# Will this change to a Trainium2 kernel pass its check?

The kernel runs 3 model parts in a row (jina, sd15, granite350) on the 8 cores of one Trainium2 chip. It is written with Tile and Bass and kept as a source tree under src/, which a build step joins into one file. The check builds it, runs it in the instruction-level simulator with the race detector on, and compares the outputs with a reference. The source before the change passes.

## The change

~~~diff
--- a/src/common/consts.py
+++ b/src/common/consts.py
@@ -9,27 +9,27 @@
     c = SimpleNamespace()
     c.eye, c.ones = r.place("eye", [128, 128]), r.place("ones", [128, 128])
     c.ramp = r.place("ramp", [128, 128], F32)
-    c.sign = r.place("sign", [128, 1], F32)
-    c.sign_row, c.own_row = r.place("sign_row", [1, 1], F32), r.place("own_row", [1, 4])
+    c.shift = r.place("shift", [128, 2], F32)
+    c.shift_row, c.own_row = r.place("shift_row", [1, 2], F32), r.place("own_row", [1, 5])
     c.eps = {e: r.place(f"eps{e}", [128, 1], F32) for e in (1e-05, 1e-06)}
     c.raw = [r.place(f"vec_raw{i}", [128, 128]) for i in range(2)]
     c.vec = [r.place(f"vec{i}", [128, 128], F32) for i in range(2)]
     return c
 def load_own(k):
     c = k.const
-    sign = k.nc.inline_tensor(np.array([[1.0], [-1.0]], np.float32), name="sign_table")
+    shift = k.nc.inline_tensor(np.array([[0.0, 1.0], [-1.0, 0.0]], np.float32), name="parity_table")
     k.stream.load("load_own", [
-        (c.sign_row, c.sign_row[:], sign[bass.ds(k.parity, 1), :]), (c.own_row, c.own_row[:, 0:3], k.ins["jina_slope"][:].unsqueeze(0)),
+        (c.shift_row, c.shift_row[:], shift[bass.ds(k.parity, 1), :]), (c.own_row, c.own_row[:, 0:3], k.ins["jina_slope"][:].unsqueeze(0)),
     ])
 def spread_own(k, bank):
     c, slope = k.const, k.jina.slope
-    with Section(k, "own", c.sign_row, c.own_row, c.ones, c.sign, slope, bank) as s:
-        d = s.dve(k.dve.tensor_copy(out=c.own_row[:, 3:4], in_=c.sign_row[:]))
+    with Section(k, "own", c.shift_row, c.own_row, c.ones, c.shift, slope, bank) as s:
+        d = s.dve(k.dve.tensor_copy(out=c.own_row[:, 3:5], in_=c.shift_row[:]))
         k.pe.wait_ge(s.DVE, d)
-        n = s.pe(k.pe.matmul(bank[:, 0:4], lhsT=c.ones[0:1, :], rhs=c.own_row[:], start=True, stop=True))
+        n = s.pe(k.pe.matmul(bank[:, 0:5], lhsT=c.ones[0:1, :], rhs=c.own_row[:], start=True, stop=True))
         k.dve.wait_ge(s.PE, n)
         s.dve(k.dve.tensor_scalar(out=slope[:], in0=bank[:, 0:3], scalar1=-1.0, scalar2=None, op0=ALU.mult))
-        s.dve(k.dve.tensor_copy(out=c.sign[:], in_=bank[:, 3:4]))
+        s.dve(k.dve.tensor_copy(out=c.shift[:], in_=bank[:, 3:5]))
 def make(k):
     c = k.const
     with Section(k, "consts", *c.eps.values()) as s:
--- a/src/jina/attend.py
+++ b/src/jina/attend.py
@@ -4,12 +4,12 @@
 from src.common.section import Section
 ACT, ALU = mybir.ActivationFunctionType, mybir.AluOpType
 def gaps(k):
-    t = k.jina
-    with Section(k, "j_gaps", t.gap, k.const.sign) as s:
+    t, shift = k.jina, k.const.shift
+    with Section(k, "j_gaps", t.gap, shift) as s:
         n = s.pool(k.pool.iota(t.gap[:], [[0, 2], [2, 640]], base=-512, channel_multiplier=-2, allow_small_or_imprecise_dtypes=True))
         k.act.wait_ge(s.POOL, n)
-        s.act(k.act.activation(out=t.gap[:, 0, :], in_=t.gap[:, 0, :], func=ACT.Abs))
-        s.act(k.act.activation(out=t.gap[:, 1, :], in_=t.gap[:, 1, :], func=ACT.Abs, bias=k.const.sign[:]))
+        for i in range(2):
+            s.act(k.act.activation(out=t.gap[:, i, :], in_=t.gap[:, i, :], func=ACT.Abs, bias=shift[:, i : i + 1]))
 def biases(k):
     t = k.jina
     with Section(k, "j_bias", t.gap, t.slope, *t.bias) as s:
--- a/src/jina/load.py
+++ b/src/jina/load.py
@@ -8,9 +8,7 @@
 def positions(k):
     t = k.jina
     x = k.ins["jina_x"][:, :].rearrange("(s p two) f -> two s p f", two=2, p=128)
-    mine, other = (x[bass.ds(at, 1)][0] for at in (k.parity, k.sp.snap(1 - k.parity)))
-    slots = [(t.x[i], t.x[i][:], (mine if i < 3 else other)[i % 3]) for i in range(6)]
-    k.stream.load("j_load_x", slots)
+    k.stream.load("j_load_x", [(t.x[i], t.x[i][:], x[i // 3, i % 3]) for i in range(6)])
 def others(k):
     t = k.jina
     k.stream.load("j_load_wqv", [_weight(k, t.wq, "q"), _weight(k, t.wv, "v")])
--- a/src/jina/qkv.py
+++ b/src/jina/qkv.py
@@ -1,4 +1,4 @@
-from concourse import mybir
+from concourse import bass, mybir
 from src.common import mm, vectors
 from src.common.section import Section
 ACT, ALU = mybir.ActivationFunctionType, mybir.AluOpType
@@ -9,10 +9,10 @@
 def keys(k):
     t = k.jina
     with Section(k, "j_keys", t.x_t, t.wk, k.ps.P0) as s:
-        s.pe(_features(k, k.ps.P0, t.wk, 0, 128, 768))
+        s.pe(_keys(k, k.ps.P0, 0, 128))
 def project(k):
     t, ps = k.jina, k.ps
-    used = (t.x_t, t.wq, t.wk, t.wv, t.k_ab, t.k_c, t.q_ab, t.q_c, t.v, k.const.vec[0], ps.P0, ps.P1, ps.b4, ps.b5, ps.b6, ps.b7)
+    used = (t.x_t, t.wq, t.wk, t.k_ab, t.k_c, t.q_ab, t.q_c, k.const.vec[0], ps.P0, ps.P1, ps.b4, ps.b5)
     with Section(k, "j_qkv", *used) as s:
         _project(k, s)
 def _turn(k, s):
@@ -31,32 +31,37 @@
         else:
             k.dve.wait_ge(s.PE, n)
             free.append((s.DVE, s.dve(k.dve.tensor_copy(out=dst, in_=src))))
-def _features(k, ps, w, lo, hi, n):
+def _keys(k, ps, lo, hi):
     t = k.jina
-    for a in range(0, n, 512):
-        b = min(n, a + 512)
-        last = mm.acc(k, ps[0 : hi - lo, a:b], ((w[:, f, lo:hi], t.x_t[:, f, a:b]) for f in range(6)))
+    for a, b in ((0, 512), (512, 768)):
+        last = mm.acc(k, ps[0 : hi - lo, a:b], ((t.wk[:, f, lo:hi], t.x_t[:, f, a:b]) for f in range(6)))
     return last
+def _queries(k, ps, lo, hi):
+    t = k.jina
+    mine = bass.ds(k.pe_parity * 384, 384)
+    return mm.acc(k, ps[0 : hi - lo, 0:384], ((t.wq[:, f, lo:hi], t.x_t[:, f, mine]) for f in range(6)))
 def _project(k, s):
     t, ps = k.jina, k.ps
     col = lambda name, i, rows: vectors.column(k, name, i, rows)
     s.dve(k.dve.tensor_scalar(out=t.k_ab[:], in0=ps.P0[:, 0:768], scalar1=col("jina_b_k", 0, 128), scalar2=None, op0=ALU.add))
-    n = s.pe(_features(k, ps.b4, t.wq, 0, 128, 384))
+    n = s.pe(_queries(k, ps.b4, 0, 128))
     k.dve.wait_ge(s.PE, n)
-    q = s.dve(k.dve.tensor_scalar(out=t.q_ab[:], in0=ps.b4[:, 0:384], scalar1=col("jina_b_q", 0, 128), scalar2=0.125, op0=ALU.add, op1=ALU.mult))
-    n = s.pe(_features(k, ps.P1, t.wk, 128, 192, 768))
+    s.dve(k.dve.tensor_scalar(out=t.q_ab[:], in0=ps.b4[:, 0:384], scalar1=col("jina_b_q", 0, 128), scalar2=0.125, op0=ALU.add, op1=ALU.mult))
+    n = s.pe(_keys(k, ps.P1, 128, 192))
     k.act.wait_ge(s.PE, n)
     s.act(k.act.activation(out=t.k_c[:], in_=ps.P1[0:64, 0:768], func=ACT.Identity, bias=col("jina_b_k", 1, 64)))
-    n = s.pe(_features(k, ps.b5, t.wq, 128, 192, 384))
+    n = s.pe(_queries(k, ps.b5, 128, 192))
     k.dve.wait_ge(s.PE, n)
     s.dve(k.dve.tensor_scalar(out=t.q_c[:], in0=ps.b5[0:64, 0:384], scalar1=col("jina_b_q", 1, 64), scalar2=0.125, op0=ALU.add, op1=ALU.mult))
-    for i, bank in enumerate((ps.b6, ps.b7, ps.b4)):
-        if bank is ps.b4:
-            k.pe.wait_ge(s.DVE, q)
-        for j in range(2):
-            block = slice(128 * (2 * i + j), 128 * (2 * i + j) + 128)
-            last = mm.acc(k, bank[:, 192 * j : 192 * j + 192], ((t.x_t[:, f, block], t.wv[:, f, :]) for f in range(6)))
-        n = s.pe(last)
-        k.act.wait_ge(s.PE, n)
-        s.act(k.act.copy(out=t.v[:, 2 * i : 2 * i + 2, :].rearrange("p a c -> p (a c)"), in_=bank[:, 0:384]))
+def values(k):
+    t, ps = k.jina, k.ps
+    banks = (ps.b6, ps.b7, ps.b5)
+    with Section(k, "j_values", t.x_t, t.wv, t.v, *banks) as s:
+        for i, bank in enumerate(banks):
+            for j in range(2):
+                block = slice(128 * (2 * i + j), 128 * (2 * i + j) + 128)
+                last = mm.acc(k, bank[:, 192 * j : 192 * j + 192], ((t.x_t[:, f, block], t.wv[:, f, :]) for f in range(6)))
+            n = s.pe(last)
+            k.act.wait_ge(s.PE, n)
+            s.act(k.act.copy(out=t.v[:, 2 * i : 2 * i + 2, :].rearrange("p a c -> p (a c)"), in_=bank[:, 0:384]))
 
--- a/src/schedule.py
+++ b/src/schedule.py
@@ -48,9 +48,10 @@
     k.dve.memset(t.wo_c[64:128], 0.0)
     for p in (t.crit, t.rest):
         k.dve.memset(p.mix[:], 0.0)
+    k.pe_parity = k.pe.snap(k.pe.partition_id() & 1)
+    j_load.positions(k)
     k.pid = k.sp.partition_id()
     k.parity = k.sp.snap(k.pid & 1)
-    j_load.positions(k)
     consts.load_own(k)
     j_load.others(k)
     vectors.load(k, name(jina.VECTORS)[:3], "act")
@@ -71,7 +72,6 @@
     j_qkv.project(k)
     j_attend.biases(k)
     j_mixer.own_rows(k)
-    g_load.past_keys(k, 0, None)
 def _keys(k, n, *banks):
     for i in range(n):
         k.keys.send(banks[i % len(banks)])
@@ -88,6 +88,9 @@
             j_attend.scores(k, u[n + 1], pair[(n + 1) % 2])
         if n < 9:
             j_attend.weigh(k, u[n], pair[n % 2])
+        if n == 0:
+            j_qkv.values(k)
+            g_load.past_keys(k, 0, None)
         if 1 <= n < 10:
             j_attend.invert(k, u[n - 1])
             j_attend.turn(k, u[n - 1])
@@ -113,14 +116,13 @@
     banks = (ps.b7[:], 0), (ps.P1[:, 0:512], 0), (ps.P1[:, 512:1024], 1)
     ffn.whole(k, j_mixer.net(k, crit), (ps.P1, ps.b6, ps.b7), banks, there)
     s_load.feed(k, there)
-    g_load.past_keys(k, 1, None)
     ffn.table(k, ffn.LOGS)
     exchange.scatter(k, crit.sums[:], crit.all[:])
     s_memory.make(k)
     exchange.gather(k, k.sd15.cross[:], k.sd15.pack[:], "side")
     vectors.make(k, 1, ps.b4)
     j_mixer.total(k, crit)
-    g_load.weights(k, "q", token.drop(k))
+    g_load.past_keys(k, 1, token.drop(k))
     _norm(k, j_mixer.job(k, crit, "m"), lambda: warm(k, ps.P1, 3, 512), lambda: None)
 def _sd15(k):
     t, ps, rest, crit = k.sd15, k.ps, k.jina.rest, k.jina.crit
@@ -134,39 +136,38 @@
     exchange.gather(k, rest.all[:], rest.x1_b[:].rearrange(FLAT), "side")
     s_own.residual(k, crit.y_t)
     s_own.scores(k)
-    g_load.weights(k, "kv", token.drop(k))
+    g_load.weights(k, "q", token.drop(k))
     turn(4)()
     s_own.values(k)
     exchange.scatter(k, sums, every)
     k.drip = ffn.drip(k, j_mixer.net(k, rest))
     ffn.table(k, ffn.TANH)
-    drip(9)()
+    drip(36)()
     ffn.table(k, ffn.LOGS)
     s_cross.total(k)
-    g_load.weights(k, "o", token.drop(k))
+    g_load.weights(k, "kvo", token.drop(k))
     norm.layer(k, s_cross.job(k, "c"))
     s_cross.add_bias(k, "sd15_b_co")
     s_cross.scores(k)
-    ffn.table(k, ffn.TANH)
-    drip(3)()
+    turn(2)()
     s_cross.values(k)
-    ffn.table(k, ffn.LOGS)
     s_cross.project(k)
-    g_keys.rotation(k)
     norm.layer(k, s_cross.job(k, "m"))
+    exchange.gather(k, every, t.h[:].rearrange(FLAT))
     rows_out.turn(k, crit.y_t, crit.y, 6, 32, ps.P0)
-    exchange.gather(k, every, t.h[:].rearrange(FLAT))
     rows_out.send(k, "j_crit", crit.y, 32, 768, k.outs[0][0:256, :])
     ffn.table(k, ffn.TANH)
     s_cross.add_bias(k, "sd15_b_down")
     j_mixer.add_bias(k, rest)
-    drip(12)()
+    drip(18)()
     there = token.new(k)
     ffn.whole(k, s_feed.net(k), (ps.P1, ps.b6, ps.b7), ((ps.b7[:], 0), (ps.P1[:, 0:512], 0), (ps.P1[:, 512:1024], 1)), there)
     g_load.past_values(k, 0, 3, there)
     exchange.scatter(k, sums, every)
-    drip(12)()
-    ffn.table(k, ffn.LOGS)
+    exchange.scatter(k, rest.sums[:], rest.all[:], "side")
+    ffn.table(k, ffn.LOGS)
+    g_keys.rotation(k)
+    _keys(k, 4, (ps.P0, 0), (ps.b4, 0), (ps.b5, 0))
     s_feed.total(k)
     g_load.past_values(k, 3, 4, token.drop(k))
     g_load.weights(k, ("gate", "up", "down"), None)
@@ -174,33 +175,27 @@
     t, ps, rest, crit = k.granite, k.ps, k.jina.rest, k.jina.crit
     every, sums = t.all[:, :, 0:128], t.sums[:, :, 0:128]
     g_project.start(k, k.sd15.y_t)
-    _keys(k, 2, (ps.P0, 0), (ps.b7, 0))
     norm.rms(k, g_project.job(k, "a"))
-    _keys(k, 2, (ps.P0, 0), (ps.b7, 0))
+    rows_out.turn(k, k.sd15.y_t, k.sd15.y, 5, 32, ps.P0)
+    rows_out.send(k, "s", k.sd15.y, 32, 640, k.outs[1][:, :])
     g_project.project(k)
-    _keys(k, 2, (ps.P0, 0), (ps.b7, 0))
-    _drip(k, 3)
     g_attend.scores(k)
-    _drip(k, 6)
+    j_mixer.total(k, rest)
     g_attend.weights(k)
-    _drip(k, 9)
-    exchange.scatter(k, rest.sums[:], rest.all[:], "side")
+    norm.center(k, j_mixer.job(k, rest, "m"))
     g_attend.values(k)
-    rows_out.turn(k, k.sd15.y_t, k.sd15.y, 5, 32, ps.P0)
+    norm.finish(k, j_mixer.job(k, rest, "m"))
     g_feed.out_project(k)
     norm.rms(k, g_project.job(k, "m"))
     exchange.gather(k, every, t.h[:].rearrange(FLAT))
-    rows_out.send(k, "s", k.sd15.y, 32, 640, k.outs[1][:, :])
-    ffn.table(k, ffn.TANH)
-    j_mixer.total(k, rest)
-    norm.center(k, j_mixer.job(k, rest, "m"))
+    ffn.table(k, ffn.TANH)
+    rows_out.turn(k, rest.y_t, rest.y, 6, 64, ps.P0)
+    rows_out.send(k, "j_rest", rest.y, 64, 768, k.outs[0][256:768, :])
+    warm(k, ps.b7, 4)
     ffn.whole(k, g_feed.net(k), (ps.P1, ps.b6, ps.b7), ((ps.b6[:], 0), (ps.b7[:], 0)))
     exchange.scatter(k, sums, every)
-    ffn.table(k, ffn.LOGS)
-    norm.finish(k, j_mixer.job(k, rest, "m"))
-    rows_out.turn(k, rest.y_t, rest.y, 6, 64, ps.P0)
+    warm(k, ps.P0, 5)
     g_feed.total(k)
     rows_out.turn(k, t.y_t, t.y, 8, 16, ps.P1)
     rows_out.send(k, "g", t.y, 16, 1024, k.outs[2][:, :], parity=False, stream=None)
-    rows_out.send(k, "j_rest", rest.y, 64, 768, k.outs[0][256:768, :])
 
~~~

## Review

No result has been printed yet. The change reorders src/schedule.py, splits the value projection out of project into a function of its own in src/jina/qkv.py and replaces sign with shift. In which order does src/schedule.py issue the loads and the Jina steps before the change?

~~~text
$ cat -n src/schedule.py | sed -n '1,80p'
1	from src.common import consts, exchange, ffn, norm, rows_out, token, vectors
2	from src.common.ctx import Ctx
3	from src.common.warm import warm
4	from src.granite import attend as g_attend
5	from src.granite import config as granite
6	from src.granite import feed as g_feed
7	from src.granite import keys as g_keys
8	from src.granite import load as g_load
9	from src.granite import plan as g_plan
10	from src.granite import project as g_project
11	from src.jina import attend as j_attend
12	from src.jina import config as jina
13	from src.jina import load as j_load
14	from src.jina import mixer as j_mixer
15	from src.jina import plan as j_plan
16	from src.jina import qkv as j_qkv
17	from src.sd15 import config as sd15
18	from src.sd15 import cross as s_cross
19	from src.sd15 import feed as s_feed
20	from src.sd15 import load as s_load
21	from src.sd15 import memory as s_memory
22	from src.sd15 import own as s_own
23	from src.sd15 import plan as s_plan
24	FLAT = "p m r -> p (m r)"
25	def run(tc, ins, outs):
26	    k = Ctx(tc, ins, outs)
27	    k.const = consts.place(k.arena)
28	    k.jina = j_plan.place(k.arena)
29	    k.sd15 = s_plan.place(k.arena, k.jina)
30	    k.granite = g_plan.place(k.arena, k.jina)
31	    k.vec_rows = vectors.table(jina.VECTORS, sd15.VECTORS + granite.VECTORS)
32	    with tc.manual_schedule():
33	        _begin(k)
34	        _jina(k)
35	        _sd15(k)
36	        _granite(k)
37	def _norm(k, job, gap, rest):
38	    norm.center(k, job)
39	    gap()
40	    norm.finish(k, job)
41	    rest()
42	def _begin(k):
43	    name = lambda layer: [n for n, _ in layer]
44	    t, ps = k.jina, k.ps
45	    j_load.keys(k)
46	    consts.make(k)
47	    k.dve.memset(k.sd15.wcq[:, :, 640:688], 0.0)
48	    k.dve.memset(t.wo_c[64:128], 0.0)
49	    for p in (t.crit, t.rest):
50	        k.dve.memset(p.mix[:], 0.0)
51	    k.pid = k.sp.partition_id()
52	    k.parity = k.sp.snap(k.pid & 1)
53	    j_load.positions(k)
54	    consts.load_own(k)
55	    j_load.others(k)
56	    vectors.load(k, name(jina.VECTORS)[:3], "act")
57	    ffn.table(k, ffn.LOGS)
58	    warm(k, ps.b7, 10)
59	    vectors.load(k, name(jina.VECTORS)[3:], "sp")
60	    j_qkv.turn(k)
61	    j_qkv.keys(k)
62	    consts.spread_own(k, ps.b6)
63	    j_attend.gaps(k)
64	    vectors.make(k, 0, ps.b7)
65	    j_load.own(k)
66	    s_load.memory(k)
67	    s_load.own(k, None)
68	    vectors.load(k, name(sd15.VECTORS + granite.VECTORS), "sp")
69	    g_keys.shift_table(k)
70	    s_load.cross(k, None)
71	    j_qkv.project(k)
72	    j_attend.biases(k)
73	    j_mixer.own_rows(k)
74	    g_load.past_keys(k, 0, None)
75	def _keys(k, n, *banks):
76	    for i in range(n):
77	        k.keys.send(banks[i % len(banks)])
78	def _drip(k, n):
79	    for _ in range(n):
80	        next(k.drip, None)
~~~

Lines 51 to 55 and 74 of src/schedule.py show the old order of parity, positions and past_keys. What do lines 80 to 159 of src/schedule.py issue around the exchanges and the cache loads?

~~~text
$ cat -n src/schedule.py | sed -n '80,159p'
80	        next(k.drip, None)
81	def _attention(k):
82	    crit, rest = k.jina.crit, k.jina.rest
83	    u = j_attend.units(crit, 0) + j_attend.units(rest, 3)
84	    pair = (k.ps.P0, k.ps.P1)
85	    j_attend.scores(k, u[0], pair[0])
86	    for n in range(11):
87	        if n < 8:
88	            j_attend.scores(k, u[n + 1], pair[(n + 1) % 2])
89	        if n < 9:
90	            j_attend.weigh(k, u[n], pair[n % 2])
91	        if 1 <= n < 10:
92	            j_attend.invert(k, u[n - 1])
93	            j_attend.turn(k, u[n - 1])
94	        if n >= 2:
95	            j_attend.mix(k, u[n - 2])
96	        if n == 4:
97	            exchange.scatter(k, crit.mix_in[:], crit.mix[:])
98	def _jina(k):
99	    t, ps = k.jina, k.ps
100	    crit, rest = t.crit, t.rest
101	    k.keys = g_keys.drip(k)
102	    next(k.keys)
103	    _attention(k)
104	    j_mixer.project(k, crit)
105	    _norm(k, j_mixer.job(k, crit, "a"), lambda: warm(k, ps.P1, 3, 512), lambda: warm(k, ps.P1, 2, 512))
106	    exchange.gather(k, crit.all[:], crit.x1_b[:].rearrange(FLAT))
107	    exchange.scatter(k, rest.mix_in[:], rest.mix[:], "side")
108	    ffn.table(k, ffn.TANH)
109	    j_mixer.add_bias(k, crit)
110	    _keys(k, 6, (ps.P0, 0), (ps.b4, 0), (ps.b5, 0))
111	    warm(k, ps.P0, 3)
112	    there = token.new(k)
113	    banks = (ps.b7[:], 0), (ps.P1[:, 0:512], 0), (ps.P1[:, 512:1024], 1)
114	    ffn.whole(k, j_mixer.net(k, crit), (ps.P1, ps.b6, ps.b7), banks, there)
115	    s_load.feed(k, there)
116	    g_load.past_keys(k, 1, None)
117	    ffn.table(k, ffn.LOGS)
118	    exchange.scatter(k, crit.sums[:], crit.all[:])
119	    s_memory.make(k)
120	    exchange.gather(k, k.sd15.cross[:], k.sd15.pack[:], "side")
121	    vectors.make(k, 1, ps.b4)
122	    j_mixer.total(k, crit)
123	    g_load.weights(k, "q", token.drop(k))
124	    _norm(k, j_mixer.job(k, crit, "m"), lambda: warm(k, ps.P1, 3, 512), lambda: None)
125	def _sd15(k):
126	    t, ps, rest, crit = k.sd15, k.ps, k.jina.rest, k.jina.crit
127	    every, sums = t.all[:, :, 0:160], t.sums[:, :, 0:160]
128	    turn = lambda n: lambda: _keys(k, n, (ps.P0, 0), (ps.b4, 0), (ps.b5, 0))
129	    drip = lambda n: lambda: _drip(k, n)
130	    _norm(k, s_own.first_job(k, crit.y_t), lambda: warm(k, ps.P1, 3, 512), lambda: None)
131	    exchange.gather(k, every, t.h[:].rearrange(FLAT))
132	    j_mixer.project(k, rest)
133	    norm.layer(k, j_mixer.job(k, rest, "a"))
134	    exchange.gather(k, rest.all[:], rest.x1_b[:].rearrange(FLAT), "side")
135	    s_own.residual(k, crit.y_t)
136	    s_own.scores(k)
137	    g_load.weights(k, "kv", token.drop(k))
138	    turn(4)()
139	    s_own.values(k)
140	    exchange.scatter(k, sums, every)
141	    k.drip = ffn.drip(k, j_mixer.net(k, rest))
142	    ffn.table(k, ffn.TANH)
143	    drip(9)()
144	    ffn.table(k, ffn.LOGS)
145	    s_cross.total(k)
146	    g_load.weights(k, "o", token.drop(k))
147	    norm.layer(k, s_cross.job(k, "c"))
148	    s_cross.add_bias(k, "sd15_b_co")
149	    s_cross.scores(k)
150	    ffn.table(k, ffn.TANH)
151	    drip(3)()
152	    s_cross.values(k)
153	    ffn.table(k, ffn.LOGS)
154	    s_cross.project(k)
155	    g_keys.rotation(k)
156	    norm.layer(k, s_cross.job(k, "m"))
157	    rows_out.turn(k, crit.y_t, crit.y, 6, 32, ps.P0)
158	    exchange.gather(k, every, t.h[:].rearrange(FLAT))
159	    rows_out.send(k, "j_crit", crit.y, 32, 768, k.outs[0][0:256, :])
~~~

Lines 51 to 55 and 74 to 146 of src/schedule.py show the old order of parity, positions, past_keys, the q, kv and o weights and drip(9). How does src/granite/keys.py hold its tables, banks and generator?

~~~text
$ cat -n src/granite/keys.py | sed -n '1,36p'
1	import numpy as np
2	from concourse import mybir
3	from src.common import mm, vectors
4	from src.common.section import Section
5	ALU = mybir.AluOpType
6	def drip(k):
7	    t, eye = k.granite, k.const.eye
8	    bank, at = yield
9	    for i in range(16):
10	        past, keys, first = t.past[i // 4], t.keys[i // 4], 4 * (i % 4)
11	        with Section(k, "g_keys", past, keys, eye, bank) as s:
12	            for j in range(4):
13	                last = mm.turn(k, bank[:, at + 128 * j : at + 128 * j + 128], past[:, first + j, :], eye[:])
14	            n = s.pe(last)
15	            dst, src = keys[:, first : first + 4, :].rearrange("p i c -> p (i c)"), bank[:, at : at + 512]
16	            if i % 2:
17	                k.act.wait_ge(s.PE, n)
18	                s.act(k.act.copy(out=dst, in_=src))
19	            else:
20	                k.dve.wait_ge(s.PE, n)
21	                s.dve(k.dve.tensor_copy(out=dst, in_=src))
22	        bank, at = yield
23	def shift_table(k):
24	    shift = np.zeros((128, 128), np.float32)
25	    for e in range(128):
26	        shift[e, e + 32 if e % 64 < 32 else e - 32] = 1.0 if e % 64 < 32 else -1.0
27	    table = k.nc.inline_tensor(shift, name="shift_table")
28	    k.stream.load("g_load_shift", [(k.granite.shift, k.granite.shift[:], table[:, :])])
29	def rotation(k):
30	    t, c = k.granite, k.const
31	    cos, sin = (vectors.column(k, f"granite350_{x}") for x in ("cos", "sin"))
32	    with Section(k, "g_rotation", t.rot, t.shift, t.q2, c.eye, c.vec[1]) as s:
33	        d = s.dve(k.dve.tensor_scalar(out=t.shift[:], in0=t.shift[:], scalar1=sin, scalar2=None, op0=ALU.mult))
34	        k.dve.wait_ge(s.DVE, d)
35	        s.dve(k.dve.scalar_tensor_tensor(out=t.rot[:], in0=c.eye[:], scalar=cos, in1=t.shift[:], op0=ALU.mult, op1=ALU.add))
36	        s.dve(k.dve.memset(t.q2[:], 0.0))
~~~

Lines 6 to 22 of src/granite/keys.py give 16 turns. Where does src/jina/plan.py place x, wv, v, k_ab and the other Jina tiles?

~~~text
$ cat -n src/jina/plan.py | sed -n '1,55p'
1	from types import SimpleNamespace
2	from src.common.arena import F32
3	from src.jina.config import CRIT, D, HIDDEN, REST, TILES
4	def place(arena):
5	    t = SimpleNamespace(crit=SimpleNamespace(part=CRIT), rest=SimpleNamespace(part=REST))
6	    _attention(t, arena.region("jina_attn"))
7	    w = arena.region("jina_weights")
8	    t.wo_ab, t.wo_c = (w.place(f"j_wo_{x}", [128, 4, D]) for x in ("ab", "c"))
9	    t.w_gate, t.w_up = (w.place(f"j_w_{x}", [128, TILES, HIDDEN]) for x in ("gate", "up"))
10	    t.w_down = w.place("j_w_down", [128, HIDDEN // 128, D])
11	    r = arena.region("jina_rows")
12	    for p in (t.crit, t.rest):
13	        _rows(p, r)
14	        _feed(p, r)
15	    t.xo = r.place("j_xo", [96, D])
16	    t.xo_t = r.place("j_xo_t", [128, TILES, 96], F32)
17	    t.y_s = r.place("s_y", [32, 640])
18	    return t
19	def _attention(t, r):
20	    t.x = [r.place(f"j_x{i}", [128, D]) for i in range(6)]
21	    t.x_t = r.place("j_x_t", [128, TILES, D])
22	    t.wq, t.wk, t.wv = (r.place(f"j_w{x}", [128, TILES, 192]) for x in "qkv")
23	    at = r.used
24	    t.gap = r.place("j_gap", [128, 2, 640], F32)
25	    after, r.used = r.used, at
26	    third = r.place("j_s2", [128, D], F32), r.place("j_p2", [128, D])
27	    r.used = after
28	    t.slope = r.place("j_slope", [128, 3], F32)
29	    t.bias = [r.place(f"j_bias{c}", [128, 2, 640], F32) for c in range(3)]
30	    t.k_ab, t.k_c = r.place("j_k_ab", [128, D]), r.place("j_k_c", [64, D])
31	    t.q_ab, t.q_c = r.place("j_q_ab", [128, 384]), r.place("j_q_c", [64, 384])
32	    t.v = r.place("j_v", [128, 6, 192])
33	    t.s = [*(r.place(f"j_s{i}", [128, D], F32) for i in range(2)), third[0]]
34	    t.p = [*(r.place(f"j_p{i}", [128, D]) for i in range(2)), third[1]]
35	    t.pt = [r.place(f"j_pt{i}", [128, D]) for i in range(2)]
36	    t.diag = [r.place(f"j_diag{i}", [128, 128]) for i in range(2)]
37	    t.low, t.sum, t.inv = ([r.place(f"j_{x}{i}", [128, 1], F32) for i in range(3)] for x in ("low", "sum", "inv"))
38	def _rows(p, r):
39	    n, rows = p.part.name, p.part.rows
40	    p.mix = r.place(f"j_mix_{n}", [128, 8, rows])
41	    p.mix_in = r.place(f"j_mix_in_{n}", [128, 8, rows])
42	    p.x1 = r.place(f"j_x1_{n}", [128, TILES, rows], F32)
43	    p.x1_b = r.place(f"j_x1_b_{n}", [128, TILES, rows])
44	    p.all = r.place(f"j_all_{n}", [128, 8, TILES * rows])
45	    p.sums = r.place(f"j_sums_{n}", [128, 8, TILES * rows])
46	    p.y_t = r.place(f"j_y_t_{n}", [128, TILES, rows])
47	    p.y = r.place(f"j_y_{n}", [rows, D])
48	    p.z, p.c, p.w = (r.place(f"j_{x}_{n}", [128, TILES, rows], F32) for x in "zcw")
49	    p.z_b, p.q = (r.place(f"j_{x}_{n}", [128, TILES, rows]) for x in ("z_b", "q"))
50	    p.r = r.place(f"j_r_{n}", [128, 2, rows], F32)
51	def _feed(p, r):
52	    n, rows = p.part.name, p.part.count
53	    p.scratch = r.used
54	    p.big = [[r.place(f"j_f{i}{j}_{n}", [128, rows], F32) for i in range(3)] for j in range(2 if rows == 256 else 1)]
55	    p.hid = [r.place(f"j_hid{m}_{n}", [128, rows]) for m in range(3)]
~~~

How does src/common/arena.py hand out memory and reuse a region?

~~~text
$ cat -n src/common/arena.py | sed -n '1,50p'
1	from types import SimpleNamespace
2	from concourse import mybir
3	F32, BF16 = mybir.dt.float32, mybir.dt.bfloat16
4	SIZE = 212768
5	BANK = 512
6	KB = 1024
7	MAP = {
8	    "const": (0, 6),
9	    "jina_weights": (6, 27),
10	    "granite_feed": (6, 12),
11	    "tokens": (33, 0.25),
12	    "jina_rows": (33.25, 59.75),
13	    "jina_attn": (93, 66),
14	    "sd15_rows": (93, 6.25),
15	    "granite_past": (99.25, 16),
16	    "granite_wq": (119, 16),
17	    "granite_wo": (135, 16),
18	    "granite_wkv": (151, 8),
19	    "sd15_weights": (159, 31),
20	    "granite_values": (159, 16),
21	    "granite_rows": (176, 13),
22	    "granite_rotation": (206, 1.75),
23	    "granite_keys": (190, 16),
24	}
25	class Region:
26	    def __init__(self, arena, start, size):
27	        self.arena, self.start, self.size, self.used = arena, start, size, 0
28	    def place(self, name, shape, dtype=BF16):
29	        nbytes = 4 if dtype == F32 else 2
30	        for n in shape[1:]:
31	            nbytes *= n
32	        at = self.used
33	        self.used = -(-(at + nbytes) // 32) * 32
34	        assert self.used <= self.size, f"{name}: {self.used} bytes, the region has {self.size}"
35	        return self.arena.nc.alloc_sbuf_tensor_at(name, list(shape), dtype, offset=self.arena.base + self.start + at)
36	class Arena:
37	    def __init__(self, nc):
38	        self.nc = nc
39	        self.base = -(-nc.sbuf_base // 32) * 32
40	        nc.alloc_sbuf_tensor("arena", [128, SIZE], mybir.dt.uint8)
41	        self.ps = SimpleNamespace()
42	        for i in range(2):
43	            setattr(self.ps, f"P{i}", nc.alloc_psum_tensor(f"P{i}", [128, 2 * BANK], F32))
44	        for i in range(4, 8):
45	            setattr(self.ps, f"b{i}", nc.alloc_psum_tensor(f"b{i}", [128, BANK], F32))
46	        self.consts, self.tokens = self.region("const"), self.region("tokens")
47	    def region(self, name, skip=0):
48	        start, size = (int(n * KB) for n in MAP[name])
49	        assert start + size <= SIZE, name
50	        return Region(self, start + skip, size - skip)
~~~

src/common/arena.py lines 7 to 23 put granite_past (99.25 to 115.25 KB) over jina_attn. Open: stale drip accumulators, x_t overwritten by past_keys, parity on PE, table and gap layout. What does src/common/section.py count and list at the end of a Section?

~~~text
$ cat -n src/common/section.py | sed -n '1,27p'
1	class Section:
2	    def __init__(self, k, name, *used):
3	        self.used, self.ended, self.done, self.total = used, [], {}, {}
4	        self.PE, self.ACT, self.DVE, self.POOL = k.sems
5	        self._body = k.tc.tile_critical(name=name, done=self.done)
6	    def __enter__(self):
7	        self._body.__enter__()
8	        return self
9	    def __exit__(self, kind, *rest):
10	        if kind is None:
11	            for sem, n in self.total.items():
12	                self.done.setdefault((sem, n), []).extend(t[:] for t in self.used)
13	        return self._body.__exit__(kind, *rest)
14	    def out(self, sem, count, *tensors):
15	        self.done.setdefault((sem, count), []).extend(t[:] for t in tensors)
16	    def _count(self, sem, inst):
17	        inst.then_inc(sem, 1)
18	        self.total[sem] = self.total.get(sem, 0) + 1
19	        return self.total[sem]
20	    def pe(self, inst):
21	        return self._count(self.PE, inst)
22	    def act(self, inst):
23	        return self._count(self.ACT, inst)
24	    def dve(self, inst):
25	        return self._count(self.DVE, inst)
26	    def pool(self, inst):
27	        return self._count(self.POOL, inst)
~~~

src/common/section.py lines 9 to 13 list the used tensors at the final count. Which banks do the drip steps keep open between yields in src/common/ffn.py?

~~~text
$ cat -n src/common/ffn.py | sed -n '80,117p'
80	    return last
81	def _leave(k, s, net, tiles, bank, at, on_act):
82	    src = bank[:, 0 : net.n * len(tiles)].rearrange("p (m r i) -> p m r i", m=len(tiles), r=8)
83	    dst = net.out[:, tiles[0] : tiles[-1] + 1]
84	    if at:
85	        (k.act if on_act else k.dve).wait_ge(s.PE, at)
86	    if on_act:
87	        return s.act(k.act.mul(dst, src, 0.5))
88	    return s.dve(k.dve.tensor_scalar(out=dst, in0=src, scalar1=0.5, scalar2=None, op0=ALU.mult))
89	def drip(k, net):
90	    ps = k.ps
91	    for m in range(len(net.widths)):
92	        for weights, bank, then in ((net.gate, ps.b4, _drip_gate), (net.up, ps.b5, _drip_up)):
93	            lo, w = sum(net.widths[:m]), net.widths[m]
94	            for f in range(net.tiles):
95	                with Section(k, "ffn_drip", net.every, weights, bank) as s:
96	                    s.pe(k.pe.matmul(bank[0:w], lhsT=weights[:, f, lo : lo + w], rhs=net.x(f), start=f == 0, stop=f == net.tiles - 1, skip_group_check=True))
97	                if f == net.tiles - 1:
98	                    then(k, net, m)
99	                yield
100	    for m in range(net.tiles):
101	        bank = (ps.b4, ps.b5)[m % 2]
102	        for unit in range(len(net.widths)):
103	            with Section(k, "ffn_drip", net.hid[unit], net.down, bank) as s:
104	                s.pe(_sums(k, net, unit, (m,), bank[:]))
105	            if unit == len(net.widths) - 1:
106	                with Section(k, "ffn_leave", net.every, bank) as s:
107	                    _leave(k, s, net, (m,), bank[:], None, m % 2 == 0)
108	            yield
109	def _drip_gate(k, net, m):
110	    g, q, u = net.tmp[m % len(net.tmp)]
111	    with Section(k, "ffn_gate", g, q, u, vectors.tile_of(k, f"{net.name}_b_gate"), k.ps.b4) as s:
112	        _gate(k, s, net, m, k.ps.b4[:], None)
113	def _drip_up(k, net, m):
114	    with Section(k, "ffn_up", *net.tmp[m % len(net.tmp)], net.hid[m], vectors.tile_of(k, f"{net.name}_b_up"), k.ps.b5) as s:
115	        _up(k, s, net, m, k.ps.b5[:], None, None, None)
116	def total(k, parts, out):
117	    return mm.acc(k, out, ((k.const.eye[:], parts[:, r, :]) for r in range(8)))
~~~

Which banks and tiles does the rest job of src/jina/mixer.py use?

~~~text
$ cat -n src/jina/mixer.py | sed -n '1,55p'
1	from types import SimpleNamespace
2	from concourse import mybir
3	from src.common import ffn, mm, vectors
4	from src.common.section import Section
5	from src.jina.config import D, EPS, TILES
6	ACT, ALU = mybir.ActivationFunctionType, mybir.AluOpType
7	def banks(k, p):
8	    return (k.ps.P1, k.ps.b6) if p.part.first == 0 else (k.ps.P0, k.ps.b5)
9	def own_rows(k):
10	    t, bank, eye = k.jina, k.ps.P1, k.const.eye
11	    with Section(k, "j_own", t.xo, t.xo_t, bank, eye, k.const.vec[0]) as s:
12	        for m in range(TILES):
13	            last = mm.turn(k, bank[:, 128 * m : 128 * m + 96], t.xo[:, 128 * m : 128 * m + 128], eye[0:96, 0:96])
14	        n = s.pe(last)
15	        k.dve.wait_ge(s.PE, n)
16	        view = bank[:, 0:768].rearrange("p (m r) -> p m r", m=TILES)[:, :, 0:96]
17	        s.dve(k.dve.tensor_tensor(out=t.xo_t[:], in0=view, in1=vectors.columns(k, "jina_b_o", TILES, 96), op=ALU.add))
18	def _added(k, s, p, n, base):
19	    rows = p.part.rows
20	    view = banks(k, p)[0][:, 0 : TILES * rows].rearrange("p (m r) -> p m r", m=TILES)
21	    k.dve.wait_ge(s.PE, n)
22	    for out in (p.z_b, p.z):
23	        d = s.dve(k.dve.tensor_tensor(out=out[:], in0=view, in1=base, op=ALU.add))
24	        s.out(s.DVE, d, out)
25	def project(k, p):
26	    t, rows, half = k.jina, p.part.rows, p.part.half
27	    wide, _ = banks(k, p)
28	    first = 0 if p.part.first == 0 else 32
29	    with Section(k, "j_project", t.wo_ab, t.wo_c, t.xo_t, p.mix_in, wide) as s:
30	        for m in range(TILES):
31	            cols = slice(128 * m, 128 * m + 128)
32	            ab = ((t.wo_ab[:, g, cols], p.mix_in[:, 2 * g : 2 * g + 2, 0:half]) for g in range(4))
33	            c = ((t.wo_c[:, g, cols], p.mix_in[:, 2 * g : 2 * g + 2, half : 2 * half]) for g in range(4))
34	            last = mm.acc(k, wide[:, rows * m : rows * m + rows], (*ab, *c))
35	        _added(k, s, p, s.pe(last), t.xo_t[:, :, first : first + rows])
36	def job(k, p, x):
37	    outs = [(p.x1_b[:], p.x1_b), (p.x1[:], p.x1)] if x == "a" else [(p.y_t[:], p.y_t)]
38	    return SimpleNamespace(
39	        z=p.z[:], z_b=p.z_b[:], src=(p.z, p.z_b), bank=banks(k, p)[1], t=p, tiles=TILES, n=p.part.rows, dim=D,
40	        gain=f"jina_g_{x}", bias=f"jina_b_{x}", eps=EPS, outs=outs,
41	    )
42	def add_bias(k, p):
43	    with Section(k, "j_bias_down", p.x1, k.const.vec[0]) as s:
44	        s.dve(k.dve.tensor_tensor(out=p.x1[:], in0=p.x1[:], in1=vectors.columns(k, "jina_b_down", TILES, p.part.rows), op=ALU.add))
45	def total(k, p):
46	    wide, _ = banks(k, p)
47	    with Section(k, "j_total", p.sums, p.x1, wide, k.const.eye) as s:
48	        _added(k, s, p, s.pe(ffn.total(k, p.sums, wide[:, 0 : TILES * p.part.rows])), p.x1[:])
49	def net(k, p):
50	    t = k.jina
51	    x = p.all[:].rearrange("p r (m i) -> p m r i", m=TILES)
52	    return SimpleNamespace(
53	        name="jina", act="gelu", tiles=TILES, widths=(128, 128, 128), n=8 * p.part.rows, x=lambda f: x[:, f], every=p.all,
54	        gate=t.w_gate, up=t.w_up, down=t.w_down, tmp=p.big, hid=p.hid, out=x,
55	    )
~~~

The drip in src/common/ffn.py closes its sums at step 36, so the split 36 plus 18 leaves none open. Hazard next: j_mixer.total and the rest norm use P0 and b5 between the Granite attention parts. Which banks do scores, weights and values of src/granite/attend.py hold across those steps?

~~~text
$ cat -n src/granite/attend.py | sed -n '1,80p'
1	from types import SimpleNamespace
2	from concourse import mybir
3	from src.common import mm
4	from src.common.section import Section
5	from src.granite.config import B, HEADS, KV, PAIRS, SCALE
6	ACT, ALU, AX = mybir.ActivationFunctionType, mybir.AluOpType, mybir.AxisListType
7	COLS = B * HEADS
8	def _views(k):
9	    ps = k.ps
10	    return SimpleNamespace(
11	        scores=ps.b7, new=ps.b6[0:64, 0:COLS], turned=ps.P1[:, 0:512], rows=ps.P1[:, 512:514], sums=ps.P1[0:64, 768:1024],
12	        mix=ps.P1[:, 0:512].rearrange("p (a i g) -> p a i g", a=2, g=4),
13	    )
14	def scores(k):
15	    t, ps, c, v = k.granite, k.ps, k.const, _views(k)
16	    with Section(k, "g_scores", *t.keys, t.q2, t.prod, t.st, *t.diag, t.low, t.high, c.eye, c.ones, ps.P1, ps.b6, ps.b7) as s:
17	        out = v.scores[:, 0:512].rearrange("p (a b h) -> p a b h", a=2, b=B)
18	        for i in range(PAIRS):
19	            b, h = divmod(i, KV)
20	            heads = slice(4 * h, 4 * h + 4)
21	            last = k.pe.matmul(out[:, :, b, heads], lhsT=t.keys[i // 16][:, i % 16, :], rhs=t.q2[:, :, b, heads], start=i == 0, stop=False, skip_group_check=True)
22	        n = s.pe(last)
23	        k.act.wait_ge(s.PE, n)
24	        a = s.act(k.act.copy(out=t.st[:], in_=v.scores[:]))
25	        for g in range(2):
26	            k.pe.matmul(v.rows[:, g : g + 1], lhsT=t.prod[:, 128 * g : 128 * g + 128], rhs=c.ones[0:64, 0:1], start=True, stop=True)
27	        k.pe.matmul(v.new, lhsT=c.ones[0:64, 0:64], rhs=t.prod[:], start=True, stop=False, skip_group_check=True)
28	        k.pe.wait_ge(s.ACT, a)
29	        for g in range(2):
30	            for parity in range(2):
31	                at = 256 * parity + 128 * g
32	                last = mm.turn(k, v.turned[:, 256 * g + 128 * parity :][:, 0:128], t.st[:, at : at + 128], c.eye[:])
33	        _maxima(k, s, s.pe(last), v.turned, v.rows)
34	def weights(k):
35	    t, ps, c, v = k.granite, k.ps, k.const, _views(k)
36	    with Section(k, "g_weights", *t.diag, t.pt, t.p_new, c.ones, ps.b6, ps.b7) as s:
37	        for g in range(2):
38	            for parity in range(2):
39	                at = 256 * parity + 128 * g
40	                last = k.pe.matmul(v.scores[:, at : at + 128], lhsT=c.ones[:], rhs=t.diag[g][:], start=False, stop=True, skip_group_check=True)
41	        n = s.pe(last)
42	        for g in range(2):
43	            last = k.pe.matmul(v.new[:, 128 * g : 128 * g + 128], lhsT=c.ones[:, 0:64], rhs=t.diag[g][:], start=False, stop=True, skip_group_check=True)
44	        m = s.pe(last)
45	        k.act.wait_ge(s.PE, n)
46	        a = s.act(k.act.activation(out=t.pt[:].rearrange("p a b h -> p (a b h)"), in_=v.scores[:], func=ACT.Exp, scale=SCALE))
47	        s.out(s.ACT, a, t.pt)
48	        k.act.wait_ge(s.PE, m)
49	        s.act(k.act.activation(out=t.p_new[:], in_=v.new, func=ACT.Exp, scale=SCALE))
50	def values(k):
51	    t, c, v = k.granite, k.const, _views(k)
52	    with Section(k, "g_values", *t.values, t.pt, t.p_new, t.inv, t.add, t.odd, t.v_new, t.mix, c.ones, k.ps.P1) as s:
53	        for i in range(PAIRS):
54	            b, h = divmod(i, KV)
55	            last = k.pe.matmul(v.mix[:, :, i], lhsT=t.values[i // 16][:, i % 16, :], rhs=t.pt[:, :, b, 4 * h : 4 * h + 4], start=True, stop=True)
56	        m = s.pe(last)
57	        n = s.pe(mm.acc(k, v.sums, ((c.ones[:, 0:64], t.pt[:, parity].rearrange("p b h -> p (b h)")) for parity in range(2))))
58	        _normalize(k, s, n, m, v.mix, v.sums)
59	def _maxima(k, s, at, turned, rows):
60	    t = k.granite
61	    k.dve.wait_ge(s.PE, at)
62	    d = s.dve(k.dve.tensor_reduce(out=t.low[:], in_=turned.rearrange("p (g n) -> p g n", g=2), axis=AX.X, op=ALU.max))
63	    k.dve.wait_ge(s.DVE, d)
64	    d = s.dve(k.dve.tensor_tensor(out=t.high[:], in0=t.low[:], in1=rows, op=ALU.max))
65	    k.dve.wait_ge(s.DVE, d)
66	    d = s.dve(k.dve.tensor_scalar(out=t.low[:], in0=t.high[:], scalar1=-1.0, scalar2=None, op0=ALU.mult))
67	    k.dve.wait_ge(s.DVE, d)
68	    for g in range(2):
69	        s.dve(k.dve.tensor_scalar(out=t.diag[g][:], in0=k.const.eye[:], scalar1=t.low[:, g : g + 1], scalar2=None, op0=ALU.mult))
70	def _normalize(k, s, n, m, mix, sums):
71	    t = k.granite
72	    value = t.v_new[:].rearrange("p b h -> p (b h)").unsqueeze(2).to_broadcast([64, 64, 4])
73	    quads = lambda ap: ap.rearrange("p (q g) -> p q g", g=4)
74	    d = s.dve(k.dve.tensor_tensor(out=quads(t.add[:]), in0=quads(t.p_new[:]), in1=value, op=ALU.mult))
75	    k.act.wait_ge(s.PE, m)
76	    a = s.act(k.act.copy(out=quads(t.odd[:]), in_=mix[64:128, 1]))
77	    k.dve.wait_ge(s.PE, m)
78	    k.dve.wait_ge(s.DVE, d)
79	    d = s.dve(k.dve.tensor_tensor(out=quads(t.add[:]), in0=mix[0:64, 0], in1=quads(t.add[:]), op=ALU.add))
80	    k.dve.wait_ge(s.PE, n)
~~~

The Granite attention keeps b6 and b7 open from scores to weights and uses P1 in values (src/granite/attend.py lines 11 to 57), so the P0 total and the b5 norm of the Jina rest rows cut into nothing live. Hazard next: the PE now computes its own parity and slices x_t with it. How do the libraries define partition_id and snap, and are there limits by engine?

~~~text
$ grep -rnE 'def (partition_id|snap|ds|_check_dynamic|tile_critical|keepalive_nop|collective|alloc_sbuf_tensor_at)\b' lib/concourse
(library or docs, not printed)
~~~

The grep showed partition_id and snap in lib/concourse/bass_primitives_rust.pyi lines 388 and 418. What do the lines of the primitives stub say about partition_id and snap on an engine such as PE?

~~~text
$ cat -n lib/concourse/bass_primitives_rust.pyi | sed -n '380,445p'
(library or docs, not printed)
~~~

The stub declares partition_id and snap on RustBassEngine, from which RustBassTensorEngine derives, and these two signatures name no engine limit; they do not settle whether a PE access may carry a register. Hazard next: x[0] to x[5] now hold even then odd positions on every core, so the order must not be needed elsewhere. What do positions, own and others in src/jina/load.py read, and with which parity value?

~~~text
$ cat -n src/jina/load.py | sed -n '1,29p'
1	from concourse import bass
2	from src.common.stream import blocks
3	TILED = "(t p) c -> p t c"
4	def _weight(k, w, x):
5	    return w, w[:], k.ins[f"jina_w_{x}"][:, :].rearrange(TILED, p=128)
6	def keys(k):
7	    k.stream.load("j_load_wk", [_weight(k, k.jina.wk, "k")], "act")
8	def positions(k):
9	    t = k.jina
10	    x = k.ins["jina_x"][:, :].rearrange("(s p two) f -> two s p f", two=2, p=128)
11	    mine, other = (x[bass.ds(at, 1)][0] for at in (k.parity, k.sp.snap(1 - k.parity)))
12	    slots = [(t.x[i], t.x[i][:], (mine if i < 3 else other)[i % 3]) for i in range(6)]
13	    k.stream.load("j_load_x", slots)
14	def others(k):
15	    t = k.jina
16	    k.stream.load("j_load_wqv", [_weight(k, t.wq, "q"), _weight(k, t.wv, "v")])
17	def own(k):
18	    t, ins = k.jina, k.ins
19	    loads, at = [], 0
20	    for p in (t.crit.part, t.rest.part):
21	        rows = ins["jina_x"][p.first : p.first + p.count, :].rearrange("(r i two) f -> r two i f", r=8, two=2)
22	        for parity in range(2):
23	            loads.append((t.xo, t.xo[at : at + p.half, :], rows[bass.ds(k.pid, 1), parity][0]))
24	            at += p.half
25	    wo = ins["jina_w_o"][:, :].rearrange("(g r) f -> r g f", r=192)
26	    loads += blocks(t.wo_ab, t.wo_ab[:], wo[0:128]) + blocks(t.wo_c, t.wo_c[0:64], wo[128:192])
27	    for w, x in ((t.w_gate, "gate"), (t.w_up, "up"), (t.w_down, "down")):
28	        loads += blocks(*_weight(k, w, x))
29	    k.stream.load("j_load_own", loads)
~~~

own in src/jina/load.py lines 17 to 29 indexes rows by k.pid and static parity, so the new x order reaches attention alone through x_t. The PE register offset in a matmul and the tracking of overlapped memory in tile_critical were not shown by any line and stay open. Does the check on the changed kernel pass?

## Verdict

1. The change orders x as even then odd positions, slices queries by a PE parity, moves values after the first weigh, regroups drips, cache turns, loads and the rest norm.
2. Layout: differences need shifts (0, 1) for even and (-1, 0) for odd queries, as the new table has; key and value order both follow x_t. The own rows use k.pid (src/jina/load.py 17-29).
3. past_keys over x_t (arena.py 13, 15): project guarded x_t before; the values section lists x_t, wv and v now, and past_keys 0 follows it.
4. Value banks b6, b7, b5 are listed in the section; b4 is no longer rewritten, so the dropped wait guards nothing.
5. Drips: 36 steps close gate and up, 18 close the down sums (ffn.py 91-108), 54 before and after. Cache turns: 6+4+2+4 = 16 (keys.py 9), halves loaded before use.
6. Banks: Granite scores hold b6 and b7, so the rest total on P0 and norm on b5 cut nothing.
7. Weighs most: the register offset in a PE matmul operand. No line refused or proved it; likely accepted, since engines share the stub. It and Tile's overlap tracking stay open.

Forecast: passes.

## The check

~~~text
tile_stack_jina_sd15_granite350.py: 36 modules, 1509 lines
Relative error of output 0 in the simulator: 3.979e-03
Relative error of output 1 in the simulator: 7.113e-03
Relative error of output 2 in the simulator: 7.384e-03
1 passed
~~~

## What the pass rests on

The check printed one pass, with relative errors of 3.979e-03, 7.113e-03 and 7.384e-03. It does not show which order keeps x_t intact until the moved value projection. What does the check report when past_keys 0 is issued ahead of values in src/schedule.py?

The order values before past_keys 0 in the n == 0 branch of _attention guards x_t. src/common/arena.py places granite_past at 99.25 KB, and two cuts of 4 KB reach 107.25 KB. x_t starts at 102 KB, after six x tiles of 1.5 KB from 93 KB. With the two lines swapped, the cache load is ordered before the value projection, so its matmuls read Granite key bytes through j_x_t. The run should stop at the check that compares a read with the tensor that last wrote the bytes.

~~~diff
--- a/src/schedule.py
+++ b/src/schedule.py
@@ -89,8 +89,8 @@
         if n < 9:
             j_attend.weigh(k, u[n], pair[n % 2])
         if n == 0:
+            g_load.past_keys(k, 0, None)
             j_qkv.values(k)
-            g_load.past_keys(k, 0, None)
         if 1 <= n < 10:
             j_attend.invert(k, u[n - 1])
             j_attend.turn(k, u[n - 1])
~~~

Bad read: the kernel should build, then the simulator should report a PE read of j_x_t, at an instruction from mm.acc, as potentially conflicting with g_past0, with no deadlock and no RaceCondition.

~~~text
tile_stack_jina_sd15_granite350.py: 36 modules, 1509 lines
E   concourse.bass_interp.WorkerFailure: Worker process crashed during simulation: 1 (exit code 1), 2 (exit code 1), 3 (exit code 1), 4 (exit code 1), 5 (exit code 1), 6 (exit code 1), 7 (exit code 1), 8 (exit code 1)
E   Worker 1 raised RuntimeError: Attempt to read data for sbuf tensor timed_kernel/j_x_t_112 (id: 25) accessed memory that's potentially conflicting with
E     - timed_kernel/g_past0_239 (debug: Some(OpDebugInfo(OpDebugInfoData { op_name: None, tensorizer_id: None, filename: Some("tile_stack_jina_sd15_granite350.py"), lineno: Some(38), bass_funcname: Some("common_arena__Region.place"), kernel_name: Some("test_tile_stack_jina_sd15_granite350:timed_kernel"), 
E    [len(self.mem_ids) = 195]
E   caused by RuntimeError: in instruction I-622: OpDebugInfo(OpDebugInfoData { op_name: None, tensorizer_id: None, filename: Some("tile_stack_jina_sd15_granite350.py"), lineno: Some(197), bass_funcname: Some("common_mm__acc"), kernel_name: Some("test_tile_stack_jina_sd15_granite350:timed_kernel"), 
E   (The other workers' errors are in this exception's `raised`, and on stderr.)
1 failed
~~~

## Why

In src/common/arena.py the region granite_past spans 99.25 to 115.25 KB, inside jina_attn; in src/jina/plan.py x_t follows six x tiles of 1.5 KB from 93 KB, so it starts at 102 KB and shares bytes with granite_past. The change moves the value matmuls, which read x_t, out of project into values, and src/schedule.py issues past_keys 0 after values in the n == 0 branch of _attention. That version passed. With just those two lines swapped, worker 1 reported a read of j_x_t, at an instruction from mm.acc, as potentially conflicting with g_past0. The runs do not isolate the PE parity slice, the shift table, the regrouped drips or the other moved loads.

In these runs the kernel held when past_keys 0 was issued after the value matmuls that read x_t, and failed when it was issued before them.

Read before the verdict: src/schedule.py:1-80, src/schedule.py:80-159, src/granite/keys.py:1-36, src/jina/plan.py:1-55, src/common/arena.py:1-50, src/common/section.py:1-27, src/common/ffn.py:80-117, src/jina/mixer.py:1-55, src/granite/attend.py:1-80, lib/concourse/bass_primitives_rust.pyi:380-445, src/jina/load.py:1-29.
